# Will this change to a Trainium2 kernel pass its check?

The kernel runs 3 model parts in a row (gemma, jetmoe, whisper) on the 8 cores of one Trainium2 chip. It is written with Tile and Bass and kept as a source tree under src/, which a build step joins into one file. The check builds it, runs it in the instruction-level simulator with the race detector on, and compares the outputs with a reference. The source before the change passes.

## The change

~~~diff
--- a/src/common/plan.py
+++ b/src/common/plan.py
@@ -132,7 +132,7 @@
         "self_pT": 6,
         "self_mix": 5,
         "memT": (0, 1),
-        "kv_beside_sums": (4, 1),
+        "kv_beside_sums": (1, 4),
         "kv": (2, 3, 4),
         "kv_last": (6, 7),
         "columns": (5, 6),
--- a/src/whisper/order.py
+++ b/src/whisper/order.py
@@ -28,16 +28,15 @@
 def first_keys(k, banks):
     k.kv_banks, k.psum = "kv_beside_sums", borrowed(banks)
     k.bg = Background(k, kv_units(k), reads)
-    k.bg.run("T00 T01 k_bias K00 T10 T11 K01 K10 K11")
+    k.bg.run("T00 T01 k_bias T10 T11")
     k.bg.settle()
     k.psum = k.map.bank
 def first_norm(k, meanwhile):
     ln1_normalize(k)
-    k.bg.run("T20 T21")
+    k.bg.run("K00 K01 T20 T21")
     k.bg.settle()
-    k.warm(2, 4)
     ln1_transpose(k)
-    k.bg.run("K20 K21")
+    k.bg.run("K10 K11")
     k.bg.settle()
     out = residual_columns(k)
     project_qkv(k, 0)
@@ -54,7 +53,7 @@
     self_scores(k, 0)
     self_scores(k, 1)
     evacuate_v(k)
-    run("T30 T31 M0")
+    run("K20 K21 T30")
     k.warm(1, 0)
     self_softmax(k, 0)
     self_softmax(k, 1)
@@ -62,27 +61,26 @@
     k.warm(1, 0)
     self_mix_o(k)
     gather_mix_o(k)
-    run("K30")
+    run("M0")
     self_transposes_c(k)
+    run("T31")
+    self_scores(k, 2)
     run("T40")
-    self_scores(k, 2)
-    run("T41")
     self_softmax(k, 2)
-    run("K31 T50")
+    run("K30 T41")
     self_mix_transpose(k, (2,))
     k.warm(1, 4)
     self_mix_c(k)
     gather_mix_c(k)
     row_tables(k)
     clear_middle_head(k)
-    run("T51 M2 K40")
-    k.bg.settle()
-    swap_k(k, 0, 4)
+    run("K31 T50 K40")
 def first_residual(k):
     run = k.bg.run
-    run("own K41")
+    run("own M2 T51")
+    swap_k(k, 0, 4)
     k.res1 = residual(k, "residual", k.xb, 4, 0, "res1")
-    o_projection(k, lambda: run("K50"), lambda: run("K51"))
+    o_projection(k, lambda: run("K41 K50"), lambda: run("K51"))
 def queries(k):
     bg = k.bg
     bg.run("norms M4 v_bias")
@@ -106,13 +104,13 @@
     swap_v(k, f, f + 1)
 def scores(k):
     cross_scores(k, 0)
-    cross_qc_tile(k)
     cross_softmax(k, 0)
     value(k, 2)
+    value(k, 3)
+    cross_qc_tile(k)
     cross_scores(k, 1)
     cross_softmax(k, 1)
     k.nc.scalar.preload_act_table_set("gelu_apprx_tanh_and_others")
-    value(k, 3)
     value(k, 4, load=False)
     cross_norm(k, 0)
     value(k, 5, load=False)
~~~

## Review

The diff reorders background units (K00, T20, M0 and others) and moves swap_k and other calls in src/whisper/order.py and reverses kv_beside_sums in src/common/plan.py. What surrounds the moved calls in order.py, and what does first_keys borrow for its banks?

~~~text
$ cat -n src/whisper/order.py | sed -n '1,80p'
1	from src.common.order import Background, look_back
2	from src.common.spread import feature_columns
3	from src.common.types import P
4	from src.whisper.columns import co_projection, o_projection, residual
5	from src.whisper.config import NK
6	from src.whisper.cross_attn import (
7	    cross_mix, cross_norm, cross_out, cross_q, cross_q_tiles, cross_qc_tile, cross_scores, cross_softmax,
8	    cross_spread, cross_transpose, fold_cq, spread_cq, swap_cq,
9	)
10	from src.whisper.cross_kv import borrowed, kv_units, reads, swap_k, swap_v
11	from src.whisper.layer_norm import ln1_normalize, ln1_transpose
12	from src.whisper.loads import late_loads
13	from src.whisper.mlp import (
14	    down, exchange_partials, final_residual, fold_up, gather_output, mlp, reduce_columns, store,
15	)
16	from src.whisper.prologue import clear_middle_head, constants, core_registers, qkv_bias, residual_columns, row_tables
17	from src.whisper.self_attn import (
18	    evacuate_qk, evacuate_v, gather_mix_c, gather_mix_o, project_qkv, self_mix_c, self_mix_o, self_mix_transpose,
19	    self_scores, self_softmax, self_transposes, self_transposes_c, swap_c,
20	)
21	def before_x(k):
22	    k.nc.scalar.preload_act_table_set("natural_log_exp_and_others")
23	    constants(k)
24	    core_registers(k)
25	def spread_vectors(k):
26	    feature_columns(k, k.rowsA, k.lnA, k.map.bank("ln_rows", [P, NK, 2]))()
27	    qkv_bias(k)
28	def first_keys(k, banks):
29	    k.kv_banks, k.psum = "kv_beside_sums", borrowed(banks)
30	    k.bg = Background(k, kv_units(k), reads)
31	    k.bg.run("T00 T01 k_bias K00 T10 T11 K01 K10 K11")
32	    k.bg.settle()
33	    k.psum = k.map.bank
34	def first_norm(k, meanwhile):
35	    ln1_normalize(k)
36	    k.bg.run("T20 T21")
37	    k.bg.settle()
38	    k.warm(2, 4)
39	    ln1_transpose(k)
40	    k.bg.run("K20 K21")
41	    k.bg.settle()
42	    out = residual_columns(k)
43	    project_qkv(k, 0)
44	    project_qkv(k, 1)
45	    out()
46	    evacuate_qk(k)
47	    swap_c(k)
48	    project_qkv(k, 2)
49	    meanwhile()
50	    k.kv_banks = "kv"
51	def self_attention(k):
52	    run, k.bg.loads = k.bg.run, late_loads(k)
53	    self_transposes(k)
54	    self_scores(k, 0)
55	    self_scores(k, 1)
56	    evacuate_v(k)
57	    run("T30 T31 M0")
58	    k.warm(1, 0)
59	    self_softmax(k, 0)
60	    self_softmax(k, 1)
61	    self_mix_transpose(k, (0, 1))
62	    k.warm(1, 0)
63	    self_mix_o(k)
64	    gather_mix_o(k)
65	    run("K30")
66	    self_transposes_c(k)
67	    run("T40")
68	    self_scores(k, 2)
69	    run("T41")
70	    self_softmax(k, 2)
71	    run("K31 T50")
72	    self_mix_transpose(k, (2,))
73	    k.warm(1, 4)
74	    self_mix_c(k)
75	    gather_mix_c(k)
76	    row_tables(k)
77	    clear_middle_head(k)
78	    run("T51 M2 K40")
79	    k.bg.settle()
80	    swap_k(k, 0, 4)
~~~

Lines 28-33 show first_keys setting k.psum to borrowed(banks) and restoring k.map.bank after settle, with kv_units, reads, swap_k and borrowed imported from src/whisper/cross_kv.py at line 10. What do borrowed and kv_units allocate, and how do K units resolve k.psum and k.kv_banks at run time?

~~~text
$ cat -n src/whisper/cross_kv.py | sed -n '1,80p'
1	from itertools import count
2	from src.common.matmul import accumulate, affine, copy, turn
3	from src.common.types import ACT, ALU, BF16, DVE, F32, P, ts
4	from src.whisper.config import HF, NF, NK
5	from src.whisper.prologue import vector_units
6	def borrowed(tiles):
7	    def place(what, shape, dtype, turn):
8	        bank, (p, *dims) = tiles[turn % len(tiles)][:], shape
9	        bank = bank if dtype == F32 else bank.bitcast(dtype)
10	        if len(dims) == 1:
11	            return bank[0:p, 0 : dims[0]]
12	        return bank[0:p, 0 : dims[0] * dims[1]].rearrange("p (a c) -> p a c", a=dims[0])
13	    return place
14	def transpose(k, f, half):
15	    def unit():
16	        pt = k.psum("memT", [P, 5, P], BF16, half)
17	        k.last = turn(k.nc, k.const.ident, [(pt[:, a, :], k.mem[f][:, 5 * half + a :: NK]) for a in range(5)])
18	        dst = k.memT[:, 5 * half : 5 * half + 5, ts(f, P)]
19	        return lambda: copy(k.nc, (DVE, ACT)[half], dst, pt[:])
20	    return unit
21	def k_heads(k, f, n, bank):
22	    cell = {}
23	    dst, bias = k.kn[:, HF * n + 128 * f : HF * n + 128 * f + 128], k.b_ckf[:, n : n + 1]
24	    cols = slice(192 * n, 192 * n + 128)
25	    def multiply(half):
26	        pairs = [(k.w_ck[half][:, a, cols], k.memT[:, 5 * half + a, ts(f, P)]) for a in range(5)]
27	        k.last = accumulate(k.nc, cell["ps"][:], pairs, first=half == 0, last=half == 1)
28	    def first():
29	        cell["ps"] = bank([P, P])
30	        multiply(0)
31	    def second():
32	        multiply(1)
33	        ps = cell["ps"]
34	        if n == 0:
35	            return lambda: k.nc.vector.tensor_scalar(out=dst, in0=ps[:], scalar1=bias, scalar2=None, op0=ALU.add)
36	        return lambda: affine(k.nc, ACT, dst, ps[:], 1.0, bias)
37	    def whole():
38	        first()
39	        return second()
40	    return first, second, whole
41	def k_middle(k, f, bank):
42	    def unit():
43	        ps = bank([P, P])
44	        for a in range(NK):
45	            for b in range(2):
46	                k.nc.tensor.matmul(
47	                    ps[64 * b : 64 * b + 64, :], lhsT=k.w_ck[a // 5][:, a % 5, 128:192],
48	                    rhs=k.memT[:, a, ts(f + b, P)], start=a == 0, stop=a == NK - 1,
49	                )
50	        def out():
51	            for b in range(2):
52	                half = slice(64 * b, 64 * b + 64)
53	                affine(k.nc, ACT, k.kco[0:64, ts(f + b, P)], ps[half, :], 1.0, k.b_ckf[half, 2:3])
54	        return out
55	    return unit
56	def v_frames(k, f, bank):
57	    cell = {}
58	    def pairs(half):
59	        return [(k.memT[:, 5 * half + a, ts(f, P)], k.w_cv[half][:, a, :]) for a in range(5)]
60	    def first():
61	        cell["ps"] = bank([P, 320])
62	        k.last = accumulate(k.nc, cell["ps"][:], pairs(0), last=False)
63	    def second():
64	        ps = cell["ps"]
65	        k.last = accumulate(k.nc, ps[:], pairs(1), first=False)
66	        return lambda: k.nc.vector.tensor_tensor(out=k.vn[:, f, :], in0=ps[:], in1=k.b_cvb[:], op=ALU.add)
67	    return first, second
68	def reads(name, pending):
69	    return pending[0] == "T" and name[0] != "T" and pending[1] == name[1]
70	def kv_units(k):
71	    turns = count()
72	    def bank(shape):
73	        return k.psum(k.kv_banks, shape, F32, next(turns))
74	    units = vector_units(k, bank)
75	    for f in range(NF):
76	        v = v_frames(k, f, bank)
77	        for n in range(2):
78	            units[f"T{f}{n}"] = transpose(k, f, n)
79	            for part, unit in zip(("a", "b", ""), k_heads(k, f, n, bank)):
80	                units[f"K{f}{n}{part}"] = unit
~~~

Lines 14-40 and 71-73 show each K unit drawing next(turns) against k.kv_banks, memT by half, k_heads n 0 leaving through vector and n 1 through affine on ACT, and reads at lines 68-69. The Background class imported in order.py line 1 decides when an evacuation is issued: how do run, settle and reads order pending copies?

~~~text
$ cat -n src/common/order.py | sed -n '1,60p'
1	from concourse import mybir
2	from src.common.types import P
3	def run(steps, count=None):
4	    while count is None or count > 0:
5	        try:
6	            next(steps)
7	        except StopIteration:
8	            return
9	        if count is not None:
10	            count -= 1
11	def start_after(tc, what, earlier, reason="keep bulk loads out of the exchange's way"):
12	    data = mybir.DependencyInfo(mybir.DependencyClass.Sync, mybir.DependencyReason.DATA)
13	    tc.add_manual_dep(what, earlier.ins.name, data, reason=reason)
14	def ignore(tc, later, earlier, reason):
15	    for one in earlier:
16	        tc.declare_no_dep(later.ins, one.ins, reason=reason)
17	def look_back(nc, tiles):
18	    nc.sync.keepalive_nop([nc.sync.lower_ap(tile[:]) for tile in tiles])
19	WIDTH = 512
20	def make_zeros(k, region):
21	    zeros = k.map.tile(region, "zeros", [P, WIDTH])
22	    k.nc.vector.memset(zeros[:], 0.0)
23	    return zeros
24	class Warm:
25	    def __init__(self, k, zeros, place=None):
26	        self.k, self.zeros = k, zeros
27	        self.place = place or (lambda bank: k.map.bank(bank, [P, WIDTH]))
28	    def __call__(self, count, bank):
29	        out, zeros = self.place(bank), self.zeros
30	        for _ in range(count):
31	            self.k.nc.tensor.matmul(out[:], zeros[:, 0:P], zeros[:], start=True, stop=True)
32	class Background:
33	    def __init__(self, k, units, needs):
34	        self.k, self.units, self.needs = k, units, needs
35	        self.evacuate, self.pending = None, ""
36	        self.loads = []
37	    def run(self, names, load=True):
38	        for name in names.split():
39	            assert not self.pending or not self.needs(name, self.pending), (name, self.pending)
40	            after = self.units.pop(name)()
41	            self.settle()
42	            self.evacuate, self.pending = after, name
43	            if self.loads and load:
44	                self.k.stream.behind([self.loads.pop(0)], self.k.last)
45	    def settle(self):
46	        if self.evacuate:
47	            self.evacuate()
48	        self.evacuate, self.pending = None, ""
~~~

Background.run at lines 37-44 issues each unit and then the previous unit's evacuation, settle issues the last, and each unit run with load true and loads left pops one load behind k.last. The bank names memT, kv_beside_sums and kv come from src/common/plan.py in the diff. Which banks overlap those of the sums, self-attention and columns?

~~~text
$ cat -n src/common/plan.py | sed -n '100,175p'
100	        "x1T": 0,
101	        "r2": 6,
102	        "w_gate": (4, 2),
103	        "w_up": (5, 3),
104	        "w_gate_section": (0, 2, 4),
105	        "w_up_section": (1, 3, 5),
106	        "y2": (6, 7),
107	    },
108	    "jetmoe": {
109	        "route": 5,
110	        "weigh": 4,
111	        "all": tuple(range(N_BANKS)),
112	        "x_turned": (6, 0),
113	        "shared": (0, 0, 6, 0),
114	        "shared_turned": (6, 7),
115	        "shared_rows": (6, 7),
116	        "gathered": (1, 2, 3, 4, 5, 7),
117	        "dense": (1, 2, 3, 6),
118	        "cut": ({"vector": 0, "scalar": 1}, {"vector": 2, "scalar": 3}, {"vector": 4}, {"scalar": 5}),
119	        "turned": ((6, 7), (6, 7), (6, 7), (6, 7)),
120	        "sums": ({"vector": 0, "scalar": 1}, {"vector": 2, "scalar": 3}, {"vector": 2}, {"scalar": 3}),
121	    },
122	    "whisper": {
123	        "ln_rows": 5,
124	        "b_qkv": 4,
125	        "hT": (7, 5),
126	        "x_own": 4,
127	        "qk": 6,
128	        "v": 7,
129	        "qkT": 5,
130	        "qkcT": 7,
131	        "self_scores": (6, 5, 7),
132	        "self_pT": 6,
133	        "self_mix": 5,
134	        "memT": (0, 1),
135	        "kv_beside_sums": (4, 1),
136	        "kv": (2, 3, 4),
137	        "kv_last": (6, 7),
138	        "columns": (5, 6),
139	        "gram": 7,
140	        "cq_rows": 0,
141	        "cq_gb": 5,
142	        "cq": 7,
143	        "cqT": 7,
144	        "cqcT": 5,
145	        "cross_scores": (0, 3),
146	        "cross_pT": (0, 1, 3, 4),
147	        "norm": 0,
148	        "cross_mix": (2, 5),
149	        "upgb": 4,
150	        "x2T": 7,
151	        "up": (0, 1, 2, 3, 4),
152	        "spread3": 6,
153	        "down": (7, 5, 0),
154	        "reduce": 4,
155	    },
156	}
~~~

Lines 122-153 show memT on banks 0 and 1, kv_beside_sums on 4 and 1, kv on 2, 3, 4, x_own on 4, b_qkv on 4, hT on 7 and 5, columns on 5 and 6. k.map.bank in order.py line 33 resolves these names, most likely in src/common/arena.py. How are the turn and bank picked, and is a bank a pool slot?

~~~text
$ cat -n src/common/arena.py | sed -n '1,70p'
1	from src.common.plan import BANKS, BANK_BYTES, N_BANKS, PLAN, SBUF_BYTES
2	from src.common.types import BF16, F32, I32
3	_BYTES = {BF16: 2, F32: 4, I32: 4}
4	_ALIGN = 32
5	def bytes_of(shape, dtype):
6	    size = _BYTES[dtype]
7	    for n in shape[1:]:
8	        size *= n
9	    return -(-size // _ALIGN) * _ALIGN
10	class Arena:
11	    def __init__(self, sbuf, psum):
12	        self.sbuf, self.psum = sbuf, psum
13	        self.claims = {}
14	        self.names = set()
15	        self.bank_tiles = 0
16	    def claim(self, layer, region):
17	        key = layer, region
18	        if key not in self.claims:
19	            start, size = PLAN[layer][region]
20	            assert start % _ALIGN == 0 and start + size <= SBUF_BYTES, key
21	            for other, (lo, hi, _) in self.claims.items():
22	                assert start + size <= lo or hi <= start, f"{key} lies on {other}, which is not free"
23	            self.claims[key] = [start, start + size, 0]
24	        return self.claims[key]
25	    def tile(self, layer, region, name, shape, dtype):
26	        claim, size = self.claim(layer, region), bytes_of(shape, dtype)
27	        start, end, used = claim
28	        assert start + used + size <= end, f"{layer} {region}: no room for {name}, {used} + {size} of {end - start}"
29	        assert (layer, name) not in self.names, f"two tiles of {layer} are named {name}"
30	        self.names.add((layer, name))
31	        claim[2] += size
32	        return self.sbuf.tile(list(shape), dtype, name=f"{layer}_{name}", offset=start + used)
33	    def bank(self, layer, bank, shape, dtype, name):
34	        assert 0 <= bank and bank + -(-bytes_of(shape, dtype) // BANK_BYTES) <= N_BANKS
35	        self.bank_tiles += 1
36	        return self.psum.tile(list(shape), dtype, name=f"{layer}_{name}_{self.bank_tiles}", offset=bank * BANK_BYTES)
37	class Space:
38	    def __init__(self, arena, layer):
39	        self.arena, self.layer = arena, layer
40	    def tile(self, region, name, shape, dtype=BF16):
41	        return self.arena.tile(self.layer, region, name, shape, dtype)
42	    def tiles(self, region, specs):
43	        return {name: self.tile(region, name, *spec) for name, *spec in specs}
44	    def free(self, *regions):
45	        for region in regions:
46	            del self.arena.claims[self.layer, region]
47	    def banks(self, what):
48	        return BANKS[self.layer][what]
49	    def bank(self, what, shape, dtype=F32, turn=0):
50	        bank = BANKS[self.layer].get(what, what)
51	        bank = bank[turn % len(bank)] if isinstance(bank, tuple) else bank
52	        return self.arena.bank(self.layer, bank, shape, dtype, what)
~~~

Arena lines 33-36 and 49-52 place each bank tile at a fixed offset picked by turn modulo the tuple. Order.py line 28 takes banks for borrowed, while ln1 functions and PSUM names appear beside it. Where in src/whisper/layer_norm.py are bank tiles created?

~~~text
$ grep -rnE '\bbank\(|first_keys|first_norm|borrowed|\.warm\b|Warm\(|vector_units|k\.psum|kv_banks|\.banks\(|def |memT|first_residual' src/whisper/layer_norm.py
6:def ln1_normalize(k):
19:def ln1_transpose(k):
20:    pt = k.map.bank("hT", [P, 6, T], BF16)
21:    pt2 = k.map.bank("hT", [P, 4, T], BF16, turn=1)
26:def token_stats(k, ST, name):
~~~

The layer_norm.py lines show ln1_transpose takes hT turn 0 (bank 7) and turn 1 (bank 5); they do not show first_keys callers or vector_units. Across src/whisper, which bank tiles are created, and where do vector units draw a bank turn?

~~~text
$ grep -rnE '\.bank\(|[^_]bank\(|first_keys\(|first_norm\(|self_attention\(|first_residual\(|sums\b.*=|def vector_units|k\.warm =|swap_k\(|k\.loads|free\(' src/whisper
src/whisper/cross_attn.py:11:    rows = k.map.bank("cq_rows", [2, CW])
src/whisper/cross_attn.py:20:    ps = k.map.bank("cq_gb", [T, 2, CW])
src/whisper/cross_attn.py:26:    ps = k.map.bank("cq", [T, CW])
src/whisper/cross_attn.py:33:    pt = k.map.bank("cqT", [P, T], BF16)
src/whisper/cross_attn.py:40:    ptc = k.map.bank("cqcT", [64, TC])
src/whisper/cross_attn.py:44:    s = k.map.bank("cross_scores", [120, 3, 512], turn=j)
src/whisper/cross_attn.py:63:    pp = k.map.bank("cross_pT", [P, 6, 120], BF16, turn=2 * j + g)
src/whisper/cross_attn.py:82:    so = k.map.bank("norm", [P, T + TC])
src/whisper/cross_attn.py:89:        k.oT = k.map.bank("cross_mix", [P, T])
src/whisper/cross_attn.py:90:        k.oC = k.map.bank("cross_mix", [64, TC], turn=1)
src/whisper/cross_kv.py:29:        cell["ps"] = bank([P, P])
src/whisper/cross_kv.py:43:        ps = bank([P, P])
src/whisper/cross_kv.py:61:        cell["ps"] = bank([P, 320])
src/whisper/cross_kv.py:72:    def bank(shape):
src/whisper/cross_kv.py:85:def swap_k(k, lo, hi):
src/whisper/prologue.py:43:    ps = k.map.bank("b_qkv", [T, 3, CW])
src/whisper/prologue.py:49:    pt = k.map.bank("x_own", [80, 2, T], BF16)
src/whisper/prologue.py:52:def vector_units(k, bank):
src/whisper/prologue.py:55:        ps = bank([P, 3])
src/whisper/prologue.py:62:        return feature_columns(k, k.rowsB, k.lnB, bank([P, NK, 4]))
src/whisper/prologue.py:64:        ps = bank([80, 2, 7])
src/whisper/prologue.py:70:        ps = bank([P, 320])
src/whisper/mlp.py:11:        k.upgb_ps = k.map.bank("upgb", [P, NM, 2])
src/whisper/mlp.py:19:    ups = [k.map.bank("up", [P, T], turn=m) for m in range(NM)]
src/whisper/mlp.py:57:    dn = [k.map.bank("down", [P, hi - lo, T], turn=b) for b, (lo, hi) in enumerate(PARTS)]
src/whisper/mlp.py:82:    pt = k.map.bank("x2T", [T, 2, 80])
src/whisper/mlp.py:89:    ps = k.map.bank("reduce", [T, CW])
src/whisper/order.py:26:    feature_columns(k, k.rowsA, k.lnA, k.map.bank("ln_rows", [P, NK, 2]))()
src/whisper/order.py:28:def first_keys(k, banks):
src/whisper/order.py:34:def first_norm(k, meanwhile):
src/whisper/order.py:51:def self_attention(k):
src/whisper/order.py:80:    swap_k(k, 0, 4)
src/whisper/order.py:81:def first_residual(k):
src/whisper/order.py:90:    swap_k(k, 4, 6)
src/whisper/columns.py:24:    yps = [k.map.bank("columns", [80, T], turn=m) for m in range(2)]
src/whisper/self_attn.py:9:        k.qk_ps = k.map.bank("qk", [T, 2, CW])
src/whisper/self_attn.py:10:        k.v_ps = k.map.bank("v", [T, CW])
src/whisper/self_attn.py:20:    ptc = k.map.bank("qkcT", [64, 2, T], BF16)
src/whisper/self_attn.py:28:    k.s_ps.append(k.map.bank("self_scores", [T, T], turn=h))
src/whisper/self_attn.py:44:    mo = k.map.bank("self_mix", [P, 2, T])
(43 lines in all)
~~~

The list (43 lines, cut at 40) does not give Warm or the first_keys caller. New order.py runs K20 K21 T30 then k.warm(1, 0), with T30 (memT half 0, bank 0 by plan.py line 134) still pending. Does whisper build Warm with its own place, and which banks reach first_keys?

~~~text
$ grep -rnE 'Warm\(|first_keys|first_norm|psum = |psum=|tile_pool\(|alloc_tile_pool|place=|place\)|release|\.warm\(|self_attention\(k|first_residual\(k' src
src/jetmoe/overflow.py:95:    k.warm(FETCH_PAD, k.map.banks("dense")[0])
src/jetmoe/shared.py:58:        step(k.nc.scalar, [(p.summed, b + 1)], lambda: k.nc.scalar.copy(rows, place), p.sent)
src/jetmoe/order.py:27:    k.warm = Warm(k, make_zeros(k, "zeros"), lambda bank: k.bank[bank])
src/whisper/order.py:28:def first_keys(k, banks):
src/whisper/order.py:29:    k.kv_banks, k.psum = "kv_beside_sums", borrowed(banks)
src/whisper/order.py:33:    k.psum = k.map.bank
src/whisper/order.py:34:def first_norm(k, meanwhile):
src/whisper/order.py:38:    k.warm(2, 4)
src/whisper/order.py:51:def self_attention(k):
src/whisper/order.py:58:    k.warm(1, 0)
src/whisper/order.py:62:    k.warm(1, 0)
src/whisper/order.py:73:    k.warm(1, 4)
src/whisper/order.py:81:def first_residual(k):
src/whisper/order.py:122:    k.warm(1, 6)
src/whisper/order.py:126:    k.warm(1, 6)
src/whisper/order.py:130:    k.warm(6, 6)
src/whisper/order.py:132:    co_projection(k, lambda: k.warm(2, 3))
src/whisper/order.py:136:    k.warm(4, 6)
src/whisper/order.py:142:    k.warm(6, 5)
src/schedule.py:21:    before_x, first_keys, first_norm, first_residual, mix, mlp_half as whisper_mlp, queries, scores, second_residual,
src/schedule.py:96:    w.warm = Warm(w, j.warm.zeros)
src/schedule.py:98:    first_keys(w, [j.bank[b] for b in j.map.banks("turned")[0]])
src/schedule.py:111:    first_norm(w, lambda: last_sums(j))
src/gemma/order_mlp.py:58:            k.ex_hid.release(k.hid_mine[n % len(k.hid_mine)])
src/gemma/order_attention.py:22:    k.warm = Warm(k, make_zeros(k, "w2"))
src/gemma/order_attention.py:23:    k.warm(9, 7)
src/gemma/order_attention.py:32:    k.warm(4, 4)
src/gemma/order_attention.py:93:    k.warm(2, 5)
src/common/arena.py:12:        self.sbuf, self.psum = sbuf, psum
src/common/order.py:25:    def __init__(self, k, zeros, place=None):
src/common/exchange.py:106:    def release(self, tile):
~~~

It does not: schedule.py line 96 builds Warm with no place, so src/common/order.py line 27 gives warm(1, 0) bank 0, and first_keys takes turned banks 6 and 7. T30's bank 0 tile is copied on DVE (cross_kv.py line 19) only when M0 runs. What do self_softmax, self_mix_transpose and self_mix_o put on DVE and the tensor engine between warm and M0?

~~~text
$ cat -n src/whisper/self_attn.py | sed -n '1,75p'
1	import concourse.bass as bass
2	from src.common.exchange import slots
3	from src.common.matmul import accumulate, copy, product, turn, turn_out
4	from src.common.norms import divide_rows, exponentials, negative_max
5	from src.common.types import ACT, ALU, BF16, DVE, P
6	from src.whisper.config import CW, NK, SCALE, T
7	def project_qkv(k, n):
8	    if n == 0:
9	        k.qk_ps = k.map.bank("qk", [T, 2, CW])
10	        k.v_ps = k.map.bank("v", [T, CW])
11	    ps = k.v_ps[:] if n == 2 else k.qk_ps[:, n, :]
12	    accumulate(k.nc, ps, [(k.hT[:, a, :], k.w_qkv[n][:, a, :]) for a in range(NK)])
13	def evacuate_qk(k):
14	    k.nc.vector.tensor_tensor(out=k.qk[:], in0=k.qk_ps[:], in1=k.b_qkvb[:, 0:2, :], op=ALU.add)
15	def evacuate_v(k):
16	    k.nc.vector.tensor_tensor(out=k.v[:], in0=k.v_ps[:], in1=k.b_qkvb[:, 2, :], op=ALU.add)
17	def self_transposes(k):
18	    turn_out(k, "qkT", DVE, k.qkT[:], [k.qk[:, n, bass.ds(k.o_at, 128)] for n in range(2)])
19	def self_transposes_c(k):
20	    ptc = k.map.bank("qkcT", [64, 2, T], BF16)
21	    for n in range(2):
22	        moves = [(ptc[0:32, n, :], k.qk[:, n, bass.ds(k.c_at, 32)]), (ptc[32:64, n, :], k.qkc_in[:, n, :])]
23	        turn(k.nc, k.const.ident, moves)
24	    copy(k.nc, DVE, k.qkcT[:], ptc[:])
25	def self_scores(k, h):
26	    nc = k.nc
27	    k.s_ps = k.s_ps if h else []
28	    k.s_ps.append(k.map.bank("self_scores", [T, T], turn=h))
29	    if h == 2:
30	        q, kk = k.qkcT[:, 0, :], k.qkcT[:, 1, :]
31	    else:
32	        p = slice(64 * h, 64 * h + 64)
33	        q, kk = k.qkT[p, 0, :], k.qkT[p, 1, :]
34	    s, hh = k.s_ps[h][:], slice(h, h + 1)
35	    accumulate(nc, s, [(k.const.ident[:T, :T], k.mask[:]), (q, kk)])
36	    negative_max(nc, k.s_nm[:, hh], k.s_mx[:, hh], s, SCALE)
37	def self_softmax(k, h):
38	    hh = slice(h, h + 1)
39	    exponentials(k.nc, k.sP[:, h, :], k.s_ps[h][:], k.s_nm[:, hh], SCALE, k.s_sum[:, hh])
40	    divide_rows(k.nc, k.sP[:, h, :], k.s_sum[:, hh], k.s_rl[:, hh])
41	def self_mix_transpose(k, heads):
42	    turn_out(k, "self_pT", DVE, k.sPT[len(heads) == 1][:], [k.sP[:, h, :] for h in heads])
43	def self_mix_o(k):
44	    mo = k.map.bank("self_mix", [P, 2, T])
45	    for j in range(2):
46	        product(k.nc, mo[:, j, :], k.v[:, bass.ds(k.o_at, 128)], k.sPT[0][:, j, :])
47	    copy(k.nc, DVE, k.mixO[0:64, :], mo[0:64, 0, :])
48	    copy(k.nc, ACT, k.mixO[64:128, :], mo[64:128, 1, :])
49	def self_mix_c(k):
50	    mc = k.map.bank("self_mix", [32, T])
51	    product(k.nc, mc[:, :], k.v[:, bass.ds(k.c_at, 32)], k.sPT[1][:, 0, :])
52	    copy(k.nc, DVE, k.mixC[:], mc[:])
53	def gather_mix_o(k):
54	    k.ex.everyone(k.MO[:], k.mixO[:], **slots(1)).wait()
55	def gather_mix_c(k):
56	    k.ex.everyone(k.MC[:], k.mixC[:], repeat="R (s q) t -> S (R s) q t", sizes=dict(s=16, q=2)).wait()
57	def swap_c(k):
58	    def moves(par):
59	        at = (128, 0)[par]
60	        return [(1, [(k.qkc_in[:, n, :], k.qk[:, n, at : at + 32])]) for n in range(2)]
61	    k.ex.swap(moves).wait()
~~~

turn_out self_pT and copy mixO go out on DVE (lines 42, 47) after tensor-engine products, all issued after warm and before M0 evacuates T30. What remains open is how the library treats the later read of T30's tile at an offset a newer tile has taken: wait, refusal or stale read. Where does lib/concourse/tile.py handle overlap and release?

~~~text
$ grep -rnE 'overlap|released tile|after (it )?(was |is )?released|deadlock|Deadlock|used after|stale|offset is not None' lib/concourse/tile.py
(library or docs, not printed)
~~~

The result did not show how a tile placed by offset over an unfinished one is treated. In lib/concourse, which lines describe a tile slot with an offset and its release?

~~~text
$ grep -rnE 'offset.*(tile|slot|pool|overlap)|(tile|slot|pool).*offset|[Rr]elease.*(last|reader|slot|wait)|SchedulingDeadlock|class .*(Deadlock|Cycle|Slot)' lib/concourse
(library or docs, not printed)
~~~

The grep pointed to lib/concourse/tile_autobufs.py lines 1576 and 1602-1613, where a release is tied to a tile's readers and writer; it did not yet show the handling of an offset. The question for these lines is whether a release waits for each access of the old tile.

~~~text
$ cat -n lib/concourse/tile_autobufs.py | sed -n '1568,1626p'
(library or docs, not printed)
~~~

A comment in those lines has a release wait, for each accessor of its tile, on that accessor or on a later fence in its stead; how a placed offset or engine order is lowered is not shown. With bank 0, the pending T30 copy and the intervening tensor and vector work read, what does the check report for the changed kernel?

## Verdict

1. The change runs K20 K21 T30 before k.warm(1, 0), where the old list was T30 T31 M0.
2. Background.run (src/common/order.py:40-42) evacuates a unit only when the next one has been issued. Formerly T31 and M0 followed T30, so both memT tiles had been copied out before warm.
3. Now T30 is pending at warm. Its tile is memT half 0, bank 0 (plan.py:134, cross_kv.py:16), and its copy goes to DVE (line 19). Warm has no own place (schedule.py:96), so it allocates bank 0 (src/common/order.py:27, arena.py:50-52).
4. That copy is issued only at run("M0"), after both softmaxes, self_mix_transpose, a second warm in bank 0, self_mix_o and gather_mix_o.
5. By a comment at tile_autobufs.py:1613, a release waits, for each accessor, on that accessor or on a later fence in its stead. Warm on the tensor engine therefore likely waits for the T30 copy. On DVE the self_pT and mixO copies stand ahead of it (self_attn.py:42, 47), and they need tensor products issued after warm. This closes a cycle if each engine keeps program order; that order was not read.
6. The reads assertion (cross_kv.py:69) does not fire for the lists visible in the diff.
7. Still open: kv_beside_sums against the other layer's sums, late load counts, swap_k's placement, and value(3) beside cross_qc_tile and cross_scores. The cycle in step 5 weighs most.

Forecast: deadlock.

## The check

~~~text
tile_stack_gemma_jetmoe_whisper_b.py: 50 modules, 3269 lines
E   concourse.bass_interp.DeadlockException: Deadlock detected!
E   Tile whisper_0_133_8412 (needed by I-8413, InstMatmult from src/common/order.py:31) is waiting for a slot of tag 'offset=0 bytes=2048 bufs=1 align_bytes=32' of pool 'psum' (bufs=1); all of that tag's slots are held by whisper_memT_132_8404.
E   If the tiles on a line above must be live at the same time, raise bufs= for their tag or give some of them another tag.
E   If tiles on the same bytes must be live at the same time, give one of them other bytes, for example with offset= or a larger ring window.
Core 0 deadlocked waiting for tile slot whisper_0_133_8412 (space=PSUM, bytes=262144, tag=Some("offset=0 bytes=2048 bufs=1 align_bytes=32_psum_98")) in I-8413
(cores stuck: [0]; every core's waits and its program are in check.log)
1 failed
~~~

## Finding the cause

The message confirms it: the warm tile whisper_0_133_8412 (common/order.py line 31) waits for whisper_memT_132_8404 in the bank at offset 0. T30 therefore needs an evacuation ahead of warm. What follows self-attention, and which pending unit stands there when swap_k is issued?

~~~text
$ cat -n src/whisper/order.py | sed -n '50,129p'
50	def self_attention(k):
51	    run, k.bg.loads = k.bg.run, late_loads(k)
52	    self_transposes(k)
53	    self_scores(k, 0)
54	    self_scores(k, 1)
55	    evacuate_v(k)
56	    run("K20 K21 T30")
57	    k.warm(1, 0)
58	    self_softmax(k, 0)
59	    self_softmax(k, 1)
60	    self_mix_transpose(k, (0, 1))
61	    k.warm(1, 0)
62	    self_mix_o(k)
63	    gather_mix_o(k)
64	    run("M0")
65	    self_transposes_c(k)
66	    run("T31")
67	    self_scores(k, 2)
68	    run("T40")
69	    self_softmax(k, 2)
70	    run("K30 T41")
71	    self_mix_transpose(k, (2,))
72	    k.warm(1, 4)
73	    self_mix_c(k)
74	    gather_mix_c(k)
75	    row_tables(k)
76	    clear_middle_head(k)
77	    run("K31 T50 K40")
78	def first_residual(k):
79	    run = k.bg.run
80	    run("own M2 T51")
81	    swap_k(k, 0, 4)
82	    k.res1 = residual(k, "residual", k.xb, 4, 0, "res1")
83	    o_projection(k, lambda: run("K41 K50"), lambda: run("K51"))
84	def queries(k):
85	    bg = k.bg
86	    bg.run("norms M4 v_bias")
87	    bg.settle()
88	    swap_k(k, 4, 6)
89	    fold_cq(k)
90	    bg.run("V00 V01")
91	    spread_cq(k)
92	    bg.run("V10")
93	    cross_q(k)
94	    bg.run("V11", load=False)
95	    swap_cq(k)
96	    cross_q_tiles(k)
97	    bg.settle()
98	    swap_v(k, 0, 2)
99	    k.kv_banks = "kv_last"
100	    k.res2 = residual(k, "residual2", k.x1f, 5, 2, "res2", more=6)
101	def value(k, f, load=True):
102	    k.bg.run("V%d0 V%d1" % (f, f), load=load)
103	    k.bg.settle()
104	    swap_v(k, f, f + 1)
105	def scores(k):
106	    cross_scores(k, 0)
107	    cross_softmax(k, 0)
108	    value(k, 2)
109	    value(k, 3)
110	    cross_qc_tile(k)
111	    cross_scores(k, 1)
112	    cross_softmax(k, 1)
113	    k.nc.scalar.preload_act_table_set("gelu_apprx_tanh_and_others")
114	    value(k, 4, load=False)
115	    cross_norm(k, 0)
116	    value(k, 5, load=False)
117	def mix(k):
118	    for j, g in ((0, 0), (1, 0), (0, 1), (1, 1)):
119	        cross_transpose(k, j, g)
120	    k.warm(1, 6)
121	    cross_mix(k, [(g, f) for g in range(2) for f in range(4)] + [(0, 4), (1, 4)], first=True)
122	    cross_norm(k, 1)
123	    cross_spread(k)
124	    k.warm(1, 6)
125	    cross_mix(k, [(0, 5), (1, 5)], last=True)
126	    cross_out(k)
127	def second_residual(k):
128	    k.warm(6, 6)
129	    fold_up(k, (0, 1, 2))
~~~

Lines 56-57 leave T30 pending at warm; lines 69-72 leave T41 (bank 1) pending at warm(1, 4), which is another bank. Line 51 sets bg.loads before K20 and K21 run, so late loads now start at different units. What does late_loads in src/whisper/loads.py load, and in which order?

~~~text
$ grep -rnE . src/whisper/loads.py
1:from src.common.stream import Load, as_row, by_partition, by_tile, whole
2:from src.whisper.config import NK, NM
3:def vectors(k):
4:    first = [(k.rowsA[n : n + 1], s) for n, s in enumerate(("g_a", "b_a"))]
5:    first += [(k.b_qkv[:, n], "b_" + s) for n, s in enumerate("qkv")]
6:    norms = [(k.rowsB[n : n + 1], s) for n, s in enumerate(("g_c", "b_c", "g_m", "b_m"))]
7:    rest = [(k.rowsO[n : n + 1], s) for n, s in enumerate(("b_o", "b_co", "b_down"))]
8:    rest += [(k.b_cv[:], "b_cv"), (k.b_cq[:], "b_cq")]
9:    groups = (([k.rowsA, k.b_qkv], first), ([k.rowsB], norms), ([k.rowsO, k.b_cv, k.b_cq], rest))
10:    return [Load(tiles, [(dst, as_row(k.ins[s])) for dst, s in rows]) for tiles, rows in groups]
11:def halves(tiles, src):
12:    return [whole(tile, src[:, 5 * n : 5 * n + 5]) for n, tile in enumerate(tiles)]
13:def mem(k, f):
14:    return whole(k.mem[f], by_tile(k.ins["mem"])[:, f])
15:def load_keys(k):
16:    keys = [mem(k, 0), *halves(k.w_ck, by_partition(k.ins["w_ck"])), *(mem(k, f) for f in (1, 2, 3))]
17:    k.stream.section("whisper_keys", [whole(k.b_ck, as_row(k.ins["b_ck"])), *keys])
18:def load_first(k):
19:    w_qkv = [whole(w, by_partition(k.ins["w_" + s])) for w, s in zip(k.w_qkv, "qkv")]
20:    k.stream.section("whisper_first", [*vectors(k), *w_qkv])
21:def load_second(k, after):
22:    wo = k.ins["w_o"][:, :].rearrange("(i r) c -> r i c", r=320)
23:    mid = k.ins["w_o"][:, :].rearrange("(i r) c -> i r c", r=320)[:, 128:192].rearrange("i (s q) c -> i s (q c)", q=2)
24:    full = Load([k.w_oO], [(k.w_oO[:, 0::2], wo[0:128]), (k.w_oO[:, 1::2], wo[192:320])])
25:    middle = Load([k.w_oC], [(k.w_oC[:].rearrange("p q c -> p (q c)"), mid)])
26:    up_bias = Load([k.b_up], [(k.b_up[:], as_row(k.ins["b_up"]))])
27:    loads = [mem(k, 4), full, middle, mem(k, 5), whole(k.w_cq, by_partition(k.ins["w_cq"]))]
28:    values = halves(k.w_cv, by_partition(k.ins["w_cv"]))
29:    k.stream.section("whisper_second", [*loads, *values, up_bias], after=after, window=[(3, 3)])
30:def late_loads(k):
31:    ins = k.ins
32:    wco = ins["w_co"][:, :].rearrange("(i r) c -> r i c", r=320)
33:    wup = by_partition(ins["w_up"])
34:    wd = by_partition(ins["w_down"])
35:    co = [(k.w_coO[:, 0::2], wco[0:128]), (k.w_coO[:, 1::2], wco[192:320]), (k.w_coC[:], wco[128:192])]
36:    up = [(k.w_up[:, a : a + 1], wup[:, a : a + 1]) for a in range(NK)]
37:    down = [(k.w_down[:, m, lo : lo + 640], wd[:, m, lo : lo + 640]) for m in range(NM) for lo in (0, 640)]
38:    return co + up + down
~~~

Order.py line 81 now calls swap_k after own, M2 and T51 with T51 pending, imported from cross_kv.py at line 10. The question for the rest of cross_kv.py is which kn and kco parts swap_k sends.

~~~text
$ cat -n src/whisper/cross_kv.py | sed -n '70,115p'
70	def kv_units(k):
71	    turns = count()
72	    def bank(shape):
73	        return k.psum(k.kv_banks, shape, F32, next(turns))
74	    units = vector_units(k, bank)
75	    for f in range(NF):
76	        v = v_frames(k, f, bank)
77	        for n in range(2):
78	            units[f"T{f}{n}"] = transpose(k, f, n)
79	            for part, unit in zip(("a", "b", ""), k_heads(k, f, n, bank)):
80	                units[f"K{f}{n}{part}"] = unit
81	            units[f"V{f}{n}"] = v[n]
82	        if f % 2 == 0:
83	            units[f"M{f}"] = k_middle(k, f, bank)
84	    return units
85	def swap_k(k, lo, hi):
86	    at = slice(128 * lo, 128 * hi)
87	    def moves(par):
88	        other = (1 - par) * HF
89	        return [
90	            (1, [(k.kx[:, at], k.kn[:, other + 128 * lo : other + 128 * hi]), (k.kcr[0:64, at], k.kco[0:64, at])])
91	        ]
92	    k.ex.swap(moves).wait()
93	def swap_v(k, lo, hi):
94	    tiles = range(lo, hi)
95	    def moves(par):
96	        own, other = (0, 192) if par == 0 else (192, 0)
97	        to_sibling = [(k.vr[:, f, 0:128], k.vn[:, f, other : other + 128]) for f in tiles]
98	        to_sibling += [(k.vr[:, f, 128:192], k.vn[:, f, 128:192]) for f in tiles]
99	        return [(1, to_sibling), (0, [(k.vo[:, f, :], k.vn[:, f, own : own + 128]) for f in tiles])]
100	    k.ex.swap(moves).wait()
~~~

The diff moves swap_k from self_attention into first_residual, and schedule.py line 21 imports first_residual. The question for schedule.py around lines 90 to 150 is which steps of the other layers stand between self_attention and first_residual, and around first_keys and first_norm.

~~~text
$ cat -n src/schedule.py | sed -n '85,150p'
85	    def hand_on(k, i):
86	        cols = batch_columns(i)
87	        n = min(cols.stop, D_WHISPER) - cols.start
88	        if n > 0:
89	            to_everyone(k.ex, w.x_landing, slice(cols.start, cols.start + n), k.near[i][0:OWN:TB, 0, 0:n])
90	    rows(j)
91	    place_first(w)
92	    place_keys(w)
93	    load_keys(w)
94	    load_ring(j, URGENT, None)
95	    load_first(w)
96	    w.warm = Warm(w, j.warm.zeros)
97	    before_x(w)
98	    first_keys(w, [j.bank[b] for b in j.map.banks("turned")[0]])
99	    for i in range(LAST):
100	        sum_batch(j, i)
101	        hand_on(j, i)
102	    handed_on = j.last_sum
103	    last_rows(j)
104	    spread_vectors(w)
105	    place_middle(w)
106	    load_second(w, handed_on)
107	    open_exchange(w)
108	    collect_first(j)
109	def whisper(j, w):
110	    place_small(w)
111	    first_norm(w, lambda: last_sums(j))
112	    end(j)
113	    place_late(w)
114	    self_attention(w)
115	    first_residual(w)
116	    store(j, 0)
117	    queries(w)
118	    settle(j)
119	    scores(w)
120	    store(j, 1)
121	    store(j, 2)
122	    mix(w)
123	    second_residual(w)
124	    whisper_mlp(w)
125	def run_program(g, j, w):
126	    gemma(g, j)
127	    gemma_to_jetmoe(g, j)
128	    jetmoe(g, j, w)
129	    jetmoe_to_whisper(j, w)
130	    whisper(j, w)
~~~

Late loads fill w_co, w_up and w_down in one list, swap_k sends kn and kco of its frames, and schedule.py lines 114-115 put nothing between self_attention and first_residual. The lines do not show the other writers of kn. With T30 ahead of K20 and K21, is its bank 0 tile free at warm?

The scheduler stops because whisper_0_133_8412, the warm tile of common/order.py line 31, waits for offset 0 while whisper_memT_132_8404 holds it. In whisper/order.py line 56 the change ends the list with T30, and Background.run (common/order.py lines 37-42) issues a unit's copy only after the next unit. T30 takes memT half 0, bank 0, and warm(1, 0) on line 57 takes bank 0 too. Its DVE copy would be issued at run("M0") on line 64, after self_mix_transpose and self_mix_o, whose DVE copies need tensor work issued after warm. The old list ended with M0, which had already sent out both memT tiles.

~~~diff
--- a/src/whisper/order.py
+++ b/src/whisper/order.py
@@ -53,7 +53,7 @@
     self_scores(k, 0)
     self_scores(k, 1)
     evacuate_v(k)
-    run("K20 K21 T30")
+    run("T30 K20 K21")
     k.warm(1, 0)
     self_softmax(k, 0)
     self_softmax(k, 1)
~~~

With T30 first, its copy is issued right after K20, so bank 0 can be released before warm, and K21, a tile of the kv banks, is the pending one. The check likely passes; the reversed kv_beside_sums and the moved swaps stay unproven.

~~~text
tile_stack_gemma_jetmoe_whisper_b.py: 50 modules, 3269 lines
Relative error of output 0 in the simulator: 7.878e-03
Relative error of output 1 in the simulator: 8.921e-03
Relative error of output 2 in the simulator: 6.096e-02
E   AssertionError: relative error 6.096367e-02 > 2e-2 in output 2
E   assert 0.060963670945741684 < 0.02
1 failed
~~~

The kernel builds and runs, and output 2 fails with relative error 6.096e-02 while outputs 0 and 1 pass. The diff also moved cross_qc_tile below cross_softmax and two values. Which tiles do cross_qc_tile, cross_scores and cross_softmax in src/whisper/cross_attn.py read and write, and what must already be in place for each?

~~~text
$ cat -n src/whisper/cross_attn.py | sed -n '8,85p'
8	from src.whisper.layer_norm import token_stats
9	def fold_cq(k):
10	    nc = k.nc
11	    rows = k.map.bank("cq_rows", [2, CW])
12	    pairs = [(k.lnB[:, a, 0:2], k.w_cq[:, a, :]) for a in range(NK)]
13	    k.last = accumulate(nc, rows[:], pairs + [(k.second[:], k.b_cq[:])])
14	    full = k.map.tile("late1", "cq_full", [2, CW], F32)
15	    copy(nc, DVE, full[:], rows[:])
16	    split(nc, k.cq_rows[:, 0, :], k.cq_rows[:, 1, :], full[:])
17	    for n in range(2):
18	        copy(nc, DVE, k.row_of[:, n, :], k.const.ident[0:2, n : n + 1].broadcast_to([2, T]))
19	def spread_cq(k):
20	    ps = k.map.bank("cq_gb", [T, 2, CW])
21	    for n in range(2):
22	        accumulate(k.nc, ps[:, n, :], [(k.row_of[:, n, :], k.cq_rows[:, part, :]) for part in range(2)])
23	    copy(k.nc, ACT, k.cq_gb[:], ps[:])
24	def cross_q(k):
25	    nc = k.nc
26	    ps = k.map.bank("cq", [T, CW])
27	    accumulate(nc, ps[:], [(k.X1[:, a, :], k.w_cq[:, a, :]) for a in range(NK)])
28	    nmean, rstd = token_stats(k, k.ST1, "ln2")
29	    tmp = k.map.tile("late1", "cq_tmp", [T, CW], F32)
30	    scaled_sum(nc, tmp[:], k.cq_gb[:, 0, :], nmean, ps[:])
31	    scaled_sum(nc, k.cq[:], tmp[:], rstd, k.cq_gb[:, 1, :])
32	def cross_q_tiles(k):
33	    pt = k.map.bank("cqT", [P, T], BF16)
34	    turn(k.nc, k.const.ident, [(pt[:], k.cq[:, bass.ds(k.o_at, 128)])])
35	    for tile, n, cols in ((k.QA, NA, slice(0, NA)), (k.QB, NB, slice(NA, T))):
36	        for h in range(2):
37	            p = slice(64 * h, 64 * h + 64)
38	            copy(k.nc, DVE, tile[p, n * h : n * h + n], pt[p, cols])
39	def cross_qc_tile(k):
40	    ptc = k.map.bank("cqcT", [64, TC])
41	    product(k.nc, ptc[:], k.cqc[:], k.const.ident[:T, bass.ds(k.t_at, TC)])
42	    copy(k.nc, DVE, k.QC[0:64, 2 * NB : 120], ptc[:])
43	def cross_scores(k, j):
44	    s = k.map.bank("cross_scores", [120, 3, 512], turn=j)
45	    flat = s[:].rearrange("p b n -> p (b n)")
46	    q = (k.QA, k.QB)[j]
47	    for lo, hi in ((0, 512), (512, 768), (768, 1024), (1024, 1280), (1280, 1536)):
48	        at = lo % HF
49	        if lo < HF:
50	            parts = [(q[:], k.kn[:, bass.ds(k.k_at + at, hi - lo)]), (k.QC[:], k.kco[:, at : at + hi - lo])]
51	        else:
52	            parts = [(q[:], k.kx[:, at : at + hi - lo]), (k.QC[:], k.kcr[:, at : at + hi - lo])]
53	        accumulate(k.nc, flat[:, lo:hi], parts[: 1 + j])
54	    k.scores = flat
55	def cross_softmax(k, j):
56	    jj, w = slice(j, j + 1), 2 * HF // (1 + j)
57	    negative_max(k.nc, k.c_nm[:, jj], k.c_mx[:, jj], k.scores, SCALE)
58	    for n in range(1 + j):
59	        cols = slice(w * n, w * n + w)
60	        exponentials(k.nc, k.P[j][:, cols], k.scores[:, cols], k.c_nm[:, jj], SCALE, k.c_sum[:, j + n : j + n + 1])
61	def cross_transpose(k, j, g):
62	    nc = k.nc
63	    pp = k.map.bank("cross_pT", [P, 6, 120], BF16, turn=2 * j + g)
64	    keys = [slice(128 * kt, 128 * kt + 128) for kt in range(6 * g, 6 * g + 6)]
65	    turn(nc, k.const.ident, [(pp[:, n, :], k.P[j][:, cols]) for n, cols in enumerate(keys)])
66	    dst = k.PT[:, 6 * g : 6 * g + 6, 0:192].rearrange("p n (h t) -> p n h t", h=2)
67	    if j == 0:
68	        copy(nc, DVE, dst[:, :, :, 0:NA], pp[:].rearrange("p n (h t) -> p n h t", h=2))
69	    else:
70	        copy(nc, DVE, dst[:, :, :, NA:T], pp[:, :, 0 : 2 * NB].rearrange("p n (h t) -> p n h t", h=2))
71	        copy(nc, ACT, k.PT[:, 6 * g : 6 * g + 6, 192:240], pp[:, :, 2 * NB : 120])
72	def cross_norm(k, j):
73	    nc = k.nc
74	    if j:
75	        nc.vector.tensor_tensor(out=k.c_sum[:, 1:2], in0=k.c_sum[:, 1:2], in1=k.c_sum[:, 2:3], op=ALU.add)
76	    rl = k.c_rl[:, j : j + 1]
77	    nc.vector.reciprocal(out=rl, in_=k.c_sum[:, j : j + 1])
78	    nc.vector.tensor_scalar_mul(k.c_R[:, j, :], k.tok[:, j, :], rl)
79	    if j:
80	        nc.vector.tensor_scalar_mul(k.c_RC[:], k.tokC[:], rl)
81	def cross_spread(k):
82	    so = k.map.bank("norm", [P, T + TC])
83	    accumulate(k.nc, so[:, 0:T], [(k.sel[:, j, :], k.c_R[:, j, :]) for j in range(2)])
84	    accumulate(k.nc, so[:, T : T + TC], [(k.const.ones[:120, :], k.c_RC[:])])
85	    copy(k.nc, ACT, k.norm[:], so[:])
~~~

Order.py runs clear_middle_head between units in self_attention, and k_bias, own, norms and v_bias are vector units, both imported from or built in src/whisper/prologue.py. Which tiles do they write, and does clear_middle_head touch kco or kcr around M0, M2 and swap_k?

~~~text
$ cat -n src/whisper/prologue.py | sed -n '1,80p'
1	import concourse.bass as bass
2	from src.common.constants import select
3	from src.common.matmul import copy, product, turn
4	from src.common.registers import by_core
5	from src.common.spread import feature_columns, gather_columns, spread_row
6	from src.common.types import ACT, ALU, AX, BF16, DVE, P, PE
7	from src.whisper.config import CW, EPS, HF, MASKED, NA, NB, NK, T, TC
8	def core_registers(k):
9	    values = dict(
10	        o_at=lambda r: 32 * (r % 2), c_at=lambda r: 128 - 128 * (r % 2), col0=lambda r: CW * r,
11	        k_at=lambda r: HF * (r % 2), t_at=lambda r: TC * (r % 2),
12	    )
13	    for name, value in by_core(k, PE, k.nc.tensor, values).items():
14	        setattr(k, name, value)
15	def constants(k):
16	    nc = k.nc
17	    nc.gpsimd.memset(k.mask[:], 0.0)
18	    select(nc, k.mask[:], ALU.is_ge, MASKED, 0, 1, -1)
19	    nc.vector.memset(k.second[:, 0:1], 0.0)
20	    nc.vector.memset(k.second[:, 1:2], 1.0)
21	    nc.vector.memset(k.eps[:], EPS)
22	    for t in (k.QA, k.QB, k.QC):
23	        nc.vector.memset(t[:], 0.0)
24	    with nc.allow_low_precision("sums of one 1 and zeros"):
25	        by_row = k.const.ident[:].rearrange("p (r s) -> p s r", s=16)
26	        nc.vector.tensor_reduce(out=k.every16[:], in_=by_row, axis=AX, op=ALU.add)
27	def clear_middle_head(k):
28	    for t in (k.kco, k.kcr):
29	        k.nc.gpsimd.memset(t[64:128, :], 0.0)
30	def row_tables(k):
31	    nc = k.nc
32	    nc.gpsimd.memset(k.sel[:], 1.0)
33	    nc.gpsimd.memset(k.tok[:], 0.0)
34	    nc.gpsimd.memset(k.tokC[:], 0.0)
35	    for j, n in enumerate((NA, NB)):
36	        select(nc, k.sel[:, j, 0:64], ALU.is_ge, 0.0, n - 1, -1, 0)
37	        select(nc, k.sel[:, j, 64:128], ALU.is_ge, 0.0, -n, 1, 0)
38	        cols = k.tok[:, j, 0:NA] if j == 0 else k.tok[:, j, NA:T]
39	        select(nc, cols, ALU.not_equal, 1.0, 0, 1, -1)
40	        select(nc, cols, ALU.not_equal, 1.0, -n, 1, -1)
41	    select(nc, k.tokC[:], ALU.not_equal, 1.0, -2 * NB, 1, -1)
42	def qkv_bias(k):
43	    ps = k.map.bank("b_qkv", [T, 3, CW])
44	    spread_row(k, ps[:], k.b_qkv[:])
45	    copy(k.nc, ACT, k.b_qkvb[:], ps[:])
46	def own_columns(k, m):
47	    return bass.ds(k.col0 + m, CW // 2, 2)
48	def residual_columns(k):
49	    pt = k.map.bank("x_own", [80, 2, T], BF16)
50	    turn(k.nc, k.const.ident, [(pt[:, m, :], k.x[:, own_columns(k, m)]) for m in range(2)])
51	    return lambda: copy(k.nc, DVE, k.xb[:], pt[:])
52	def vector_units(k, bank):
53	    nc = k.nc
54	    def k_bias():
55	        ps = bank([P, 3])
56	        for n in range(2):
57	            gather_columns(k, ps[:, n : n + 1], k.b_ck[:, 192 * n : 192 * n + 128])
58	        for lo in (0, 64):
59	            gather_columns(k, ps[lo : lo + 64, 2:3], k.b_ck[:, 128:192])
60	        return lambda: copy(nc, DVE, k.b_ckf[:], ps[:])
61	    def norms():
62	        return feature_columns(k, k.rowsB, k.lnB, bank([P, NK, 4]))
63	    def own():
64	        ps = bank([80, 2, 7])
65	        for m in range(2):
66	            product(nc, ps[:, m, 0:4], k.rowsB[:, own_columns(k, m)], k.const.ident[:4, :4])
67	            gather_columns(k, ps[:, m, 4:7], k.rowsO[:, m::2])
68	        return lambda: copy(nc, DVE, k.own[:], ps[:])
69	    def v_bias():
70	        ps = bank([P, 320])
71	        spread_row(k, ps[:], k.b_cv[:])
72	        return lambda: copy(nc, ACT, k.b_cvb[:], ps[:])
73	    return dict(k_bias=k_bias, norms=norms, own=own, v_bias=v_bias)
~~~

QA, QB and QC are set in cross_attn.py lines 35-42, and cross_scores(1) is the reader of QC that still follows it; clear_middle_head clears rows 64:128, M units write rows 0:64. Neither explains output 2. k_bias (prologue.py lines 54-60) does draw a borrowed bank: does moving T11 ahead of T10 keep it intact until its copy?

Output 2 is wrong because k_bias loses its sums before they are copied. In first_keys, borrowed (cross_kv.py lines 6-8) maps turns onto the two jetmoe tiles of banks 6 and 7 (schedule.py line 98). k_bias draws turn 0, and T10, half 0, is also turn 0, so both use tiles[0]. The change removed K00 from between them in whisper/order.py line 31. Background.run issues T10's transposes (line 40) before k_bias's copy to b_ckf (line 41), and the tile is one and the same, so no slot guards it and the copy reads T10's data. The key bias is then wrong in each K and M unit. The old list put K00, turn 1, after k_bias, so its copy went out before T10.

~~~diff
--- a/src/whisper/order.py
+++ b/src/whisper/order.py
@@ -28,7 +28,7 @@
 def first_keys(k, banks):
     k.kv_banks, k.psum = "kv_beside_sums", borrowed(banks)
     k.bg = Background(k, kv_units(k), reads)
-    k.bg.run("T00 T01 k_bias T10 T11")
+    k.bg.run("T00 T01 k_bias T11 T10")
     k.bg.settle()
     k.psum = k.map.bank
 def first_norm(k, meanwhile):
~~~

T11 writes the other borrowed tile, so the k_bias copy is issued before T10 overwrites tiles[0], and neighbours in the list alternate between the two tiles. Output 2 should likely fall back under 2e-2, and the check should pass.

~~~text
tile_stack_gemma_jetmoe_whisper_b.py: 50 modules, 3269 lines
Relative error of output 0 in the simulator: 7.878e-03
Relative error of output 1 in the simulator: 8.921e-03
Relative error of output 2 in the simulator: 1.002e-02
1 passed
~~~

The fix was run again with one part left out at a time (lines of the changed kernel):
- src/whisper/order.py:31: needed; without it: E   AssertionError: relative error 6.096367e-02 > 2e-2 in output 2
- src/whisper/order.py:56: needed; without it: E   concourse.bass_interp.DeadlockException: Deadlock detected!

## Why

Background.run issues a unit's copy after the next unit. In src/whisper/order.py line 56 ended with T30, whose memT tile holds bank 0; warm(1, 0) takes that bank, and T30's copy came at run("M0"), behind the self_pT and mixO copies. The build stopped with whisper_0_133_8412 waiting for whisper_memT_132_8404; the runs do not isolate which later step closes the cycle. At line 31 T10 followed k_bias on the same borrowed tile and overwrote its sums before their copy; output 2 was off by 6.096e-02. Leaving out either fix brought its failure back.

The verdict held, but the first patch's forecast missed that k_bias and T10 share tiles[0].

In these runs, giving a pending unit's bank or borrowed tile to other work before its copy was issued failed; issuing a unit on another one in between held there.

Read before the verdict: src/whisper/order.py:1-80, src/whisper/cross_kv.py:1-80, src/common/order.py:1-60, src/common/plan.py:100-175, src/common/arena.py:1-70, src/whisper/self_attn.py:1-75, lib/concourse/tile_autobufs.py:1568-1626.
